# Will this change to a Trainium2 kernel pass its check?

The kernel runs 3 model parts in a row (fnetl, yuan, dsdec) on the 8 cores of one Trainium2 chip. It is written with Tile and Bass and kept as a source tree under src/, which a build step joins into one file. The check builds it, runs it in the instruction-level simulator with the race detector on, and compares the outputs with a reference. The source before the change passes.

## The change

~~~diff
--- a/src/dsdec/stage_enter.py
+++ b/src/dsdec/stage_enter.py
@@ -3,6 +3,7 @@
     nc, a, pe, act, dve = kit.nc, kit.arena, kit.pe, kit.act, kit.dve
     with kit.section("dsdec_enter") as s:
         half = KD // 2
+        kit.warm(s, 4, 3)
         for part in range(2):
             total = a.bank(part, 192)
             for r in range(8):
--- a/src/schedule.py
+++ b/src/schedule.py
@@ -54,10 +54,10 @@
 def dsdec(kit):
     nc, a, send = kit.nc, kit.arena, kit.exchange.send
     stage_cache.prepare_weights(kit)
+    stage_cache.turn_sequence(kit, 1)
     stage_enter.run(kit)
     stage_queries.run(kit)
     send(scatter(a["QS"][:], a["GQ"][:]))
-    stage_cache.turn_sequence(kit, 1)
     stage_cache.turn_sequence(kit, 2)
     stage_attend.run(kit)
     send(scatter(a["CS"][:], a["GC"][:]))
--- a/src/yuan/attend.py
+++ b/src/yuan/attend.py
@@ -103,16 +103,23 @@
     p.values_leave(1, full[1], dve, nc.vector)
     p.values_leave(2, full[2], dve, nc.vector)
     act.hold(nc.tensor, heads[0].raised[1])
-    turned = heads[0].turned_leave(heads[0].turn(), act, nc.scalar)
+    kit.warm(s, 5, 1)
+    full = heads[0].turn()
+    turned = heads[0].turned_leave(full, act, nc.scalar)
     heads[1].normalise()
+    act.hold(nc.tensor, heads[1].raised[1])
+    kit.warm(s, 0, 0.6)
     act.hold(nc.tensor, turned)
     for line, count in p.values_out:
         line.hold(nc.tensor, count)
     mixed = heads[0].mix()
-    turned = heads[1].turned_leave(heads[1].turn(), dve, nc.vector)
+    full = heads[1].turn()
+    turned = heads[1].turned_leave(full, dve, nc.vector)
+    kit.warm(s, 0, 0.6)
     pe.hold(nc.scalar, mixed)
     act.tick(nc.scalar.copy(a["MIX"][:, 0, :], a.bank(MIXED[0], T)))
     dve.hold(nc.tensor, turned)
     pe.hold(nc.scalar, heads[1].mix())
+    kit.warm(s, 0, 0.4)
     return act.tick(nc.scalar.copy(a["MIX"][:, 1, :], a.bank(MIXED[1], T)))
 
--- a/src/yuan/stage_attention.py
+++ b/src/yuan/stage_attention.py
@@ -5,7 +5,7 @@
 def run(kit):
     nc, a, pe, act, dve = kit.nc, kit.arena, kit.pe, kit.act, kit.dve
     with kit.section("yuan_attention") as s:
-        kit.warm(s, 7, 5)
+        kit.warm(s, 7, 8)
         mixed = attend.run(kit, s)
         kit.stream.feed(until="WDN", after=(pe, 2))
         act.hold(nc.tensor, mixed)
--- a/src/yuan/stage_ffn.py
+++ b/src/yuan/stage_ffn.py
@@ -10,7 +10,7 @@
         parts = [a[f"IN{part}"][:].rearrange("p r (k t) -> p r k t", k=KD // 2) for part in range(2)]
         made = []
         pool.tick(zero_tail(nc.gpsimd, a["HID"]))
-        kit.warm(s, 7, 5)
+        kit.warm(s, 7, 7)
         def products(m, part):
             first, count = FT[m]
             for k in range(KD // 2):
~~~

## Review

The change adds warm calls, moves turn_sequence(kit, 1) ahead of the enter stage, and adds a hold in the attention code. Where in src/ is warm defined and called, and where is turn_sequence defined and called?

~~~text
$ grep -rnE 'warm|turn_sequence' src
src/schedule.py:60:    stage_cache.turn_sequence(kit, 1)
src/schedule.py:61:    stage_cache.turn_sequence(kit, 2)
src/common/kit.py:20:    def warm(self, s, bank, microseconds):
src/fnetl/stage_ffn.py:82:        kit.warm(s, BIAS_BANK - 1, 5)
src/fnetl/stage_norm.py:15:        kit.warm(s, 3, 5)
src/dsdec/stage_cache.py:50:def turn_sequence(kit, b):
src/dsdec/stage_ffn.py:11:        kit.warm(s, 5, 4)
src/dsdec/stage_finish.py:7:        kit.warm(s, 4, 4)
src/yuan/stage_ffn.py:13:        kit.warm(s, 7, 5)
src/yuan/stage_attention.py:8:        kit.warm(s, 7, 5)
src/yuan/stage_norm.py:13:        kit.warm(s, 4, 5)
~~~

The grep showed warm defined at src/common/kit.py line 20 with seven present calls, and turn_sequence defined at src/dsdec/stage_cache.py line 50, called at src/schedule.py lines 60 and 61. What does warm write, on which bank, and with what ordering?

~~~text
$ cat -n src/common/kit.py | sed -n '1,25p'
1	from src.common.arena import Arena
2	from src.common.exchange import Exchange
3	from src.common.lines import Line
4	from src.common.section import Section
5	from src.common.stream import Stream
6	class Kit:
7	    def __init__(self, tc, ins, outs):
8	        self.tc, self.nc, self.ins, self.outs = tc, tc.nc, ins, outs
9	        nc = tc.nc
10	        self.pe = Line(tc, nc.tensor, "pe")
11	        self.act = Line(tc, nc.scalar, "act")
12	        self.dve = Line(tc, nc.vector, "dve")
13	        self.pool = Line(tc, nc.gpsimd, "pool")
14	        self.lines = (self.pe, self.act, self.dve, self.pool)
15	        self.arena = Arena(nc)
16	        self.stream = Stream(tc)
17	        self.exchange = Exchange(tc)
18	    def section(self, name):
19	        return Section(self, name)
20	    def warm(self, s, bank, microseconds):
21	        nc, zero = self.nc, self.arena["ZERO"]
22	        for _ in range(round(microseconds / 0.11)):
23	            ins = nc.tensor.matmul(self.arena.bank(bank, 256), zero[:, :128], zero[:], start=True, stop=True)
24	        self.pe.tick(ins)
25	        s.ends(self.pe, zero)
~~~

Kit.warm issues matmuls of tile ZERO into 256 columns of the bank, with no hold, ticks pe once and calls s.ends on ZERO. How do Line.tick and Line.hold count, and which value does hold wait for?

~~~text
$ cat -n src/common/lines.py | sed -n '1,13p'
1	class Line:
2	    def __init__(self, tc, engine, name):
3	        self.engine = engine
4	        self.sem = tc.alloc_semaphore(f"line_{name}")
5	        self.n = 0
6	    def tick(self, instruction):
7	        instruction.then_inc(self.sem, 1)
8	        self.n += 1
9	        return self.n
10	    def hold(self, engine, count=None):
11	        engine.wait_ge(self.sem, self.n if count is None else count)
12	    def chain(self):
13	        self.engine.wait_ge(self.sem, self.n)
~~~

Warm writes arena.bank(bank, 256). How does the arena place tiles and PSUM banks?

~~~text
$ cat -n src/common/arena.py | sed -n '1,33p'
1	from concourse import mybir
2	from src.common.plan import PLACES, REGIONS
3	BANK = 512
4	SIZE = {mybir.dt.bfloat16: 2, mybir.dt.float32: 4}
5	class Arena:
6	    def __init__(self, nc):
7	        self.nc, self.placed = nc, {}
8	        total = sum(REGIONS.values())
9	        nc.alloc_sbuf_tensor("arena", [128, total], mybir.dt.uint8, align_bytes=64)
10	        base = nc.sbuf_base - total
11	        self.start = {}
12	        for name, size in REGIONS.items():
13	            self.start[name] = base
14	            base += size
15	        self.touched = set()
16	        self.used = set()
17	        self.banks = [nc.alloc_psum_tensor(f"bank{i}", [128, BANK], mybir.dt.float32) for i in range(8)]
18	    def __getitem__(self, name):
19	        self.used.add(name)
20	        if name not in self.placed:
21	            region, offset, shape, dtype = PLACES[name]
22	            size = SIZE[dtype]
23	            for n in shape[1:]:
24	                size *= n
25	            assert offset + size <= REGIONS[region], (name, offset + size, REGIONS[region])
26	            self.placed[name] = self.nc.alloc_sbuf_tensor_at(name, list(shape), dtype, offset=self.start[region] + offset)
27	        return self.placed[name]
28	    def get(self, *names):
29	        return [self[name] for name in names]
30	    def bank(self, i, cols, *, rows=128, at=0, dtype=mybir.dt.float32):
31	        self.touched.add(i)
32	        whole = self.banks[i][:]
33	        return (whole if dtype == mybir.dt.float32 else whole.bitcast(dtype))[:rows, at : at + cols]
~~~

The arena takes its places from src/common/plan.py. Where in SBUF does the plan place the tiles of the dsdec stages?

~~~text
$ cat -n src/common/plan.py | sed -n '81,136p'
81	    "P": ("D", 5376, (128, 2, 3, 320), bf),
82	    "QK": ("D", 9216, (128, 4, 320), bf),
83	    "AB": ("D", 11776, (128, 2, 2, 320), bf),
84	    "MIX": ("D", 14336, (128, 2, 320), bf),
85	    "X2": ("W1", 0, (128, 16, 40), f32),
86	    "HT": ("W2", 0, (128, 16, 40), f32),
87	    "SQ2": ("W2", 2560, (128, 16, 40), bf),
88	    "H2T0": ("W2", 3840, (128, 8, 40), bf),
89	    "H2T1": ("W2", 4480, (128, 8, 40), bf),
90	    "HID": ("W6", 0, (128, 6, 320), bf),
91	    "SG": ("W9", 0, (128, 2, 320), bf),
92	    "Y1T": ("W8", 0, (128, 16, 40), bf),
93	    "Y1R": ("W11", 0, (128, 2048), bf),
94	    "XM": ("W11", 0, (128, 16, 24), bf),
95	    "P24": ("W7", 0, (128, 2, 8, 24), bf),
96	    "WG3": ("A", 0, (128, 16, 684), bf),
97	    "WU3": ("A", 21888, (128, 16, 684), bf),
98	    "LATT": ("B", 0, (128, 4, 3, 1024), bf),
99	    "ROTT": ("B", 24576, (128, 3, 1024), bf),
100	    "WQ3": ("D", 0, (128, 16, 384), bf),
101	    "WKV": ("D", 12288, (128, 16, 72), bf),
102	    "LAT": ("F", 0, (128, 3, 8, 512), bf),
103	    "ROT": ("F", 24576, (128, 3, 8, 64), bf),
104	    "WUK": ("H", 0, (128, 4, 256), bf),
105	    "WUV": ("H", 2048, (128, 4, 256), bf),
106	    "WUKT": ("B", 30720, (128, 2, 512), bf),
107	    "WO3": ("H", 4096, (128, 2, 2048), bf),
108	    "GX0": ("W2", 0, (128, 8, 192), bf),
109	    "GX1": ("W2", 3072, (128, 8, 192), bf),
110	    "X3T": ("W12", 0, (128, 16, 24), bf),
111	    "GO": ("OUT", 0, (128, 8, 384), bf),
112	    "X4": ("W1", 0, (128, 16, 24), f32),
113	    "HT3": ("W2", 0, (128, 16, 24), f32),
114	    "DR": ("W2", 0, (128, 576), f32),
115	    "SQ3": ("W2", 2560, (128, 16, 24), bf),
116	    "H3T": ("W2", 3840, (128, 16, 24), bf),
117	    "PR": ("W6", 0, (128, 1040), bf),
118	    "PRT": ("W6", 2080, (128, 9, 96), bf),
119	    "CTX": ("W6", 3808, (128, 512), bf),
120	    "OS": ("W7", 0, (128, 16, 24), bf),
121	    "Y2T": ("W8", 0, (128, 16, 24), bf),
122	    "SG3": ("W9", 0, (128, 6, 24), f32),
123	    "FS0": ("W9", 576, (128, 8, 24), bf),
124	    "FS1": ("W9", 960, (128, 8, 24), bf),
125	    "HID3": ("W9", 1344, (128, 6, 24), bf),
126	    "Y2R": ("W11", 0, (128, 2048), bf),
127	    "QS": ("W13", 0, (128, 8, 36), bf),
128	    "GQ": ("W13", 576, (128, 8, 36), bf),
129	    "CS": ("W13", 1152, (128, 8, 24), bf),
130	    "GC": ("W13", 1536, (128, 8, 24), bf),
131	    "QB": ("W13", 1920, (128, 4, 24), bf),
132	    "MX3": ("W13", 2112, (128, 2, 24), bf),
133	    "LNT": ("W13", 2208, (128, 5, 3), bf),
134	    "PD": ("W13", 2240, (128, 3), bf),
135	    "LNB": ("D", 14592, (128, 512), bf),
136	}
~~~

turn_sequence starts at line 50 of this file. Which tiles, banks and holds do turn_sequence and prepare_weights use?

~~~text
$ cat -n src/dsdec/stage_cache.py | sed -n '1,58p'
1	from concourse import mybir
2	from src.common.constants import IDENT, TURN_D
3	from src.common.layout import cols
4	from src.common.stream import Load
5	from src.dsdec.config import KC, TILES
6	ALU, BF = mybir.AluOpType, mybir.dt.bfloat16
7	def turn_tiles(kit, banks, jobs):
8	    nc, a, pe = kit.nc, kit.arena, kit.pe
9	    left = []
10	    for n, (dst, tiles, rows) in enumerate(jobs):
11	        if n >= len(banks):
12	            line, count = left[n - len(banks)]
13	            line.hold(nc.tensor, count)
14	        width = 128 * len(tiles)
15	        out = a.bank(banks[n % len(banks)], width, rows=rows, dtype=BF)
16	        for j, tile in enumerate(tiles):
17	            ins = nc.tensor.transpose(out[:, 128 * j : 128 * j + 128], tile, a["CB"][:, :128])
18	        line, engine = (kit.dve, nc.vector) if n % 2 else (kit.act, nc.scalar)
19	        copy = nc.vector.tensor_copy if n % 2 else nc.scalar.copy
20	        pe.hold(engine, pe.tick(ins))
21	        left.append((line, line.tick(copy(dst, out))))
22	def prepare_weights(kit):
23	    nc, a, pe, act, dve = kit.nc, kit.arena, kit.pe, kit.act, kit.dve
24	    with kit.section("dsdec_prepare") as s:
25	        nc.vector.memset(a["M3S"][:], 0.0)
26	        nc.vector.memset(a["QP"][:], 0.0)
27	        dve.tick(nc.vector.memset(a["QS"][:], 0.0))
28	        s.ends(dve, a["QS"])
29	        turn = nc.vector.tensor_scalar_mul(a["M3"][:64, 64:128], a["CB"][:64, TURN_D : TURN_D + 64], a["TURN3"][:64, 1:2])
30	        dve.tick(turn)
31	        dve.chain()
32	        m3, cos = a["M3"][:64, 0:64], a["TURN3"][:64, 0:1]
33	        rotation = nc.vector.scalar_tensor_tensor(m3, a["CB"][:64, IDENT : IDENT + 64], cos, a["M3"][:64, 64:128], ALU.mult, ALU.add)
34	        dve.hold(nc.scalar, dve.tick(rotation))
35	        kit.stream.aside(nc.scalar, [Load("M3S", a["M3S"], a["M3S"][8:72, :], m3)])
36	        s.at(kit.stream.side, kit.stream.side_count, (a["M3"],))
37	        jobs = [(a["WUKT"][:, h, :], [a["WUK"][:, k, 128 * h : 128 * h + 128] for k in range(KC)], 128) for h in range(2)]
38	        turn_tiles(kit, (0, 1, 2, 3), jobs + sequence_jobs(kit, 0))
39	        s.last()
40	        s.ends(pe, *a.get("WUK", "LAT", "ROT", "CB"))
41	        s.ends(act, *a.get("WUKT", "LATT", "ROTT"))
42	        s.ends(dve, *a.get("WUKT", "LATT", "ROTT", "QP", "M3", "M3S", "TURN3"))
43	        s.ends_all(pe, act, dve)
44	def sequence_jobs(kit, b):
45	    a, jobs = kit.arena, []
46	    for k in range(KC):
47	        tiles = [a["LAT"][:, b, t, cols(k)] for t in range(TILES)]
48	        jobs.append((a["LATT"][:, k, b, :], tiles, 128))
49	    return jobs + [(a["ROTT"][:64, b, :], [a["ROT"][:, b, t, :] for t in range(TILES)], 64)]
50	def turn_sequence(kit, b):
51	    a, pe, act, dve = kit.arena, kit.pe, kit.act, kit.dve
52	    with kit.section(f"dsdec_turn{b}") as s:
53	        turn_tiles(kit, (0, 1, 2, 3), sequence_jobs(kit, b))
54	        s.last()
55	        s.ends(pe, *a.get("LAT", "ROT", "CB"))
56	        s.ends(act, *a.get("LATT", "ROTT"))
57	        s.ends(dve, *a.get("LATT", "ROTT"))
58	        s.ends_all(pe, act, dve)
~~~

The change adds warm on bank 4 to the enter stage. Which banks and holds does the enter stage use?

~~~text
$ cat -n src/dsdec/stage_enter.py | sed -n '1,20p'
1	from src.dsdec.config import KD
2	def run(kit):
3	    nc, a, pe, act, dve = kit.nc, kit.arena, kit.pe, kit.act, kit.dve
4	    with kit.section("dsdec_enter") as s:
5	        half = KD // 2
6	        for part in range(2):
7	            total = a.bank(part, 192)
8	            for r in range(8):
9	                ins = nc.tensor.matmul(total, a["CB"][:, :128], a[f"GX{part}"][:, r, :], start=r == 0, stop=r == 7)
10	            line, engine = (act, nc.scalar) if part else (dve, nc.vector)
11	            copy = nc.scalar.copy if part else nc.vector.tensor_copy
12	            pe.hold(engine, pe.tick(ins))
13	            s.ends(pe, a[f"GX{part}"])
14	            x = a["X3T"][:, half * part : half * part + half, :]
15	            line.tick(copy(x, total.rearrange("p (m t) -> p m t", m=half)))
16	            s.ends(line, a["X3T"])
17	        kit.stream.feed(20, after=(pe, pe.n))
18	        s.last()
19	        s.ends(pe, a["CB"])
20	        s.ends_all(pe, act, dve)
~~~

Which banks, tiles and holds does the queries stage use, now that turn_sequence for sequence 1 stands before it?

~~~text
$ cat -n src/dsdec/stage_queries.py | sed -n '1,48p'
1	from concourse import mybir
2	from src.dsdec import small_norm
3	from src.dsdec.config import B, DOWN, KC, KD, SCALE
4	ACTF = mybir.ActivationFunctionType
5	def contract(kit, out, weights, first, count, moving):
6	    for k in range(KD):
7	        ins = kit.nc.tensor.matmul(out, weights[:, k, first : first + count], moving[:, k, :], start=k == 0, stop=k == KD - 1)
8	    return ins
9	def by_owner(block, b=3):
10	    return block.rearrange("p k (s b) -> p k s b", b=b)
11	def run(kit):
12	    nc, a, pe, act, dve = kit.nc, kit.arena, kit.pe, kit.act, kit.dve
13	    with kit.section("dsdec_queries") as s:
14	        x3, h = a["X3T"][:], a["H3T"]
15	        squared = act.tick(nc.scalar.activation(a["SQ3"][:], x3, ACTF.Square))
16	        dve.hold(nc.tensor, small_norm.run(kit, x3, "dsdec_g_a", a.bank(7, B), squared=squared))
17	        heads = a.bank(0, 4 * B).rearrange("p (j t) -> p j t", j=4)
18	        for j, (first, count) in enumerate(((0, 128), (192, 128), (128, 64), (320, 64))):
19	            ins = contract(kit, heads[:count, j, :], a["WQ3"], first, count, h)
20	        pe.hold(nc.scalar, pe.tick(ins))
21	        nc.scalar.copy(a["QB"][:, 0:2, :], heads[:, 0:2, :])
22	        raw = act.tick(nc.scalar.copy(a["QB"][:64, 2:4, :], heads[:64, 2:4, :]))
23	        down = a.bank(1, B, rows=DOWN)
24	        pe.hold(nc.vector, pe.tick(contract(kit, down, a["WKV"], 0, DOWN, h)))
25	        dve.tick(nc.vector.tensor_copy(a["QS"][:DOWN, :, 30:33], down.rearrange("p (s b) -> p s b", b=3)))
26	        act.hold(nc.tensor, raw)
27	        for head in range(2):
28	            latent = a.bank(2 + head, KC * B).rearrange("p (k t) -> p k t", k=KC)
29	            for k in range(KC):
30	                ins = nc.tensor.matmul(latent[:, k, :], a["WUKT"][:, head, 128 * k : 128 * k + 128], a["QB"][:, head, :], start=True, stop=True)
31	            line, engine = (dve, nc.vector) if head else (act, nc.scalar)
32	            scaled = nc.vector.tensor_scalar_mul if head else nc.scalar.mul
33	            pe.hold(engine, pe.tick(ins))
34	            out = a["QS"][:, :, 0:24].rearrange("p s (k b h) -> p k s b h", k=KC, h=2)[:, :, :, :, head]
35	            line.tick(scaled(out, by_owner(latent), SCALE))
36	        turned = a.bank(4, 2 * B, rows=64).rearrange("p (h t) -> p h t", h=2)
37	        for head in range(2):
38	            ins = nc.tensor.matmul(turned[:, head, :], a["M3"][:64, 0:64], a["QB"][:64, 2 + head, :], start=True, stop=True)
39	        pe.hold(nc.scalar, pe.tick(ins))
40	        out = a["QS"][:64, :, 24:30].rearrange("p s (b h) -> p h s b", h=2)
41	        act.tick(nc.scalar.mul(out, by_owner(turned), SCALE))
42	        s.ends(act, a["QS"])
43	        s.ends(dve, a["QS"])
44	        s.last()
45	        s.ends(pe, *a.get("SQ3", "ONES_B", "H3T", "WQ3", "WKV", "WUKT", "QB", "M3"))
46	        s.ends(act, *a.get("X3T", "SQ3", "LNR", "EPS", "QB"))
47	        s.ends(dve, *a.get("X3T", "HT3", "H3T", "LNR", "VECB"))
48	        s.ends_all(pe, act, dve)
~~~

The change adds four warm calls and one hold in this file. Who writes and reads banks 5 and 0 around them?

~~~text
$ cat -n src/yuan/attend.py | sed -n '1,80p'
1	from concourse import mybir
2	from src.common.constants import CAUSAL
3	from src.yuan.config import T, TT
4	from src.yuan.project import Projection, keys, queries
5	ACTF, ALU, AX = mybir.ActivationFunctionType, mybir.AluOpType, mybir.AxisListType
6	SCORES = ((4, 5, 6), (7, 0, 1))
7	TURNED, MIXED = (5, 6), (2, 3)
8	STARTS = (0, 320, 520)
9	class Head:
10	    def __init__(self, kit, head):
11	        self.kit, self.head = kit, head
12	        stat = kit.arena["STAT"][:, 16 + 16 * head : 32 + 16 * head]
13	        self.low, self.total, self.rate = (stat[:, 3 * j : 3 * j + 3] for j in range(3))
14	        self.scored, self.found, self.raised, self.scaled = [], [], [], []
15	    def weights(self, i):
16	        first, rows = TT[i]
17	        return self.kit.arena["P"][:rows, self.head, i, : first + rows]
18	    def score(self):
19	        kit, nc, a = self.kit, self.kit.nc, self.kit.arena
20	        k, q, ident = keys(kit, self.head), queries(kit, self.head), a["CB"]
21	        for i, (first, rows) in enumerate(TT):
22	            s = a.bank(SCORES[self.head][i], first + rows, rows=rows)
23	            nc.tensor.matmul(s, q[:, first : first + rows], k[:, : first + rows], start=True, stop=False)
24	            causal = ident[:rows, CAUSAL : CAUSAL + rows]
25	            ins = nc.tensor.matmul(s[:, first : first + rows], ident[:rows, :rows], causal, start=False, stop=True)
26	            self.scored.append(kit.pe.tick(ins))
27	    def maxima(self):
28	        kit, nc = self.kit, self.kit.nc
29	        for i, (first, rows) in enumerate(TT):
30	            kit.pe.hold(nc.vector, self.scored[i])
31	            s = kit.arena.bank(SCORES[self.head][i], first + rows, rows=rows)
32	            self.found.append(kit.dve.tick(nc.vector.tensor_reduce(self.low[:rows, i : i + 1], s, AX.X, ALU.max, negate=True)))
33	    def exponentials(self):
34	        kit, nc = self.kit, self.kit.nc
35	        for i, (first, rows) in enumerate(TT):
36	            kit.dve.hold(nc.scalar, self.found[i])
37	            s = kit.arena.bank(SCORES[self.head][i], first + rows, rows=rows)
38	            ins = nc.scalar.activation(
39	                self.weights(i), s, ACTF.Exp, bias=self.low[:rows, i : i + 1], accum_out=self.total[:rows, i : i + 1]
40	            )
41	            self.raised.append(kit.act.tick(ins))
42	    def normalise(self):
43	        kit, nc = self.kit, self.kit.nc
44	        for i, (_, rows) in enumerate(TT):
45	            kit.act.hold(nc.vector, self.raised[i])
46	            kit.dve.tick(nc.vector.reciprocal(self.rate[:rows, i : i + 1], self.total[:rows, i : i + 1]))
47	        for i, (_, rows) in enumerate(TT):
48	            kit.dve.hold(nc.vector, kit.dve.n - 2 + i if i == 0 else kit.dve.n)
49	            w = self.weights(i)
50	            self.scaled.append(kit.dve.tick(nc.vector.tensor_scalar_mul(w, w, self.rate[:rows, i : i + 1])))
51	    def turn(self):
52	        kit, nc, a = self.kit, self.kit.nc, self.kit.arena
53	        flat = a.bank(TURNED[self.head], 600, dtype=mybir.dt.bfloat16)
54	        for i, (first, rows) in enumerate(TT):
55	            kit.dve.hold(nc.tensor, self.scaled[i])
56	            for j in range(i + 1):
57	                at, cols = STARTS[j] + first - TT[j][0], TT[j][1]
58	                block = a["P"][:rows, self.head, i, TT[j][0] : TT[j][0] + cols]
59	                ins = nc.tensor.transpose(flat[:cols, at : at + rows], block, a["CB"][:rows, :rows])
60	        return kit.pe.tick(ins)
61	    def turned_leave(self, full, line, engine):
62	        kit, a = self.kit, self.kit.arena
63	        copy = kit.nc.scalar.copy if line is kit.act else kit.nc.vector.tensor_copy
64	        flat = a.bank(TURNED[self.head], 600, dtype=mybir.dt.bfloat16)
65	        kit.pe.hold(engine, full)
66	        for j, (first, rows) in enumerate(TT):
67	            ins = copy(a["PTT"][:rows, self.head, j, : T - first], flat[:rows, STARTS[j] : STARTS[j] + T - first])
68	        return line.tick(ins)
69	    def mix(self):
70	        a, out = self.kit.arena, self.kit.arena.bank(MIXED[self.head], T)
71	        for j, (first, rows) in enumerate(TT):
72	            v = a["V"][:rows, j, 128 * self.head : 128 * self.head + 128]
73	            ins = self.kit.nc.tensor.matmul(out[:, first:], v, a["PTT"][:rows, self.head, j, : T - first], start=j == 0, stop=j == 2)
74	        return self.kit.pe.tick(ins)
75	def run(kit, s):
76	    nc, a, pe, act, dve = kit.nc, kit.arena, kit.pe, kit.act, kit.dve
77	    p, heads = Projection(kit), [Head(kit, 0), Head(kit, 1)]
78	    p.raw(0)
79	    p.raw(1)
80	    p.turn(0)
~~~

The earlier lines showed that head 0 scores on banks 4, 5, 6 and head 1 on 7, 0, 1, with raised holding the counts of the exponentials. Does the run body fill heads[1].raised before the new hold, and what else stands on PE?

~~~text
$ cat -n src/yuan/attend.py | sed -n '75,117p'
75	def run(kit, s):
76	    nc, a, pe, act, dve = kit.nc, kit.arena, kit.pe, kit.act, kit.dve
77	    p, heads = Projection(kit), [Head(kit, 0), Head(kit, 1)]
78	    p.raw(0)
79	    p.raw(1)
80	    p.turn(0)
81	    p.raw(2)
82	    p.turn(1)
83	    p.raw(3)
84	    s.ends(pe, *a.get("GZ", "WK", "WQ"))
85	    p.turn(2)
86	    act.hold(nc.tensor, p.turned[1])
87	    heads[0].score()
88	    heads[0].maxima()
89	    heads[0].exponentials()
90	    p.turn(3)
91	    act.hold(nc.tensor, p.turned[3])
92	    dve.hold(nc.tensor, p.products[3])
93	    heads[1].score()
94	    heads[1].maxima()
95	    kit.pool.hold(nc.tensor, p.by_block)
96	    full = [p.values(0), p.values(1)]
97	    act.hold(nc.tensor, heads[0].raised[0])
98	    full.append(p.values(2))
99	    s.ends(pe, *a.get("GZC", "WV"))
100	    heads[0].normalise()
101	    heads[1].exponentials()
102	    p.values_leave(0, full[0], act, nc.scalar)
103	    p.values_leave(1, full[1], dve, nc.vector)
104	    p.values_leave(2, full[2], dve, nc.vector)
105	    act.hold(nc.tensor, heads[0].raised[1])
106	    turned = heads[0].turned_leave(heads[0].turn(), act, nc.scalar)
107	    heads[1].normalise()
108	    act.hold(nc.tensor, turned)
109	    for line, count in p.values_out:
110	        line.hold(nc.tensor, count)
111	    mixed = heads[0].mix()
112	    turned = heads[1].turned_leave(heads[1].turn(), dve, nc.vector)
113	    pe.hold(nc.scalar, mixed)
114	    act.tick(nc.scalar.copy(a["MIX"][:, 0, :], a.bank(MIXED[0], T)))
115	    dve.hold(nc.tensor, turned)
116	    pe.hold(nc.scalar, heads[1].mix())
117	    return act.tick(nc.scalar.copy(a["MIX"][:, 1, :], a.bank(MIXED[1], T)))
~~~

Which banks do the projection, raw, turn and values parts use, and which engine reads them?

~~~text
$ cat -n src/yuan/project.py | sed -n '1,57p'
1	from concourse import mybir
2	from src.common.constants import TURN_Y
3	from src.yuan.config import KZ, SCALE, T, TT
4	MULT = mybir.AluOpType.mult
5	ORDER = (("WK", 0), ("WQ", 0), ("WK", 1), ("WQ", 1))
6	RAW, TURNED, VALUES = (0, 1), (2, 3), (2, 3, 4)
7	class Projection:
8	    def __init__(self, kit):
9	        self.kit, a = kit, kit.arena
10	        self.z = a["GZ"][:].rearrange("p r (k t) -> p r k t", k=KZ)
11	        self.products, self.turns, self.turned, self.values_out = [], [], [], []
12	        by_block = a["GZC"][:].rearrange("p k (r t) -> p k r t", r=8)
13	        self.by_block = kit.pool.tick(kit.nc.gpsimd.tensor_copy(by_block, self.z.rearrange("p r k t -> p k r t")))
14	    def raw(self, j):
15	        kit, (name, head) = self.kit, ORDER[j]
16	        nc, a, pe, dve = kit.nc, kit.arena, kit.pe, kit.dve
17	        if j >= 2:
18	            dve.hold(nc.tensor, self.products[j - 2])
19	        out = a.bank(RAW[j % 2], T)
20	        for k in range(KZ):
21	            w = a[name][:, k, 128 * head : 128 * head + 128]
22	            ins = nc.tensor.matmul(out, w, self.z[:, :, k, :], start=k == 0, stop=k == KZ - 1)
23	        pe.hold(nc.vector, pe.tick(ins))
24	        if j >= 2:
25	            pe.hold(nc.vector, self.turns[j - 2])
26	        ab = a["AB"][:, j % 2]
27	        nc.vector.tensor_tensor(ab[:, 0, :], out, a["COS2"][:], MULT)
28	        self.products.append(dve.tick(nc.vector.tensor_tensor(ab[:, 1, :], out, a["SIN2"][:], MULT)))
29	    def turn(self, j):
30	        kit = self.kit
31	        nc, a, pe, act, dve = kit.nc, kit.arena, kit.pe, kit.act, kit.dve
32	        if j >= 2:
33	            act.hold(nc.tensor, self.turned[j - 2])
34	        dve.hold(nc.tensor, self.products[j])
35	        out, ab = a.bank(TURNED[j % 2], T), a["AB"][:, j % 2]
36	        nc.tensor.matmul(out, a["CB"][:, :128], ab[:, 0, :], start=True, stop=False)
37	        ins = nc.tensor.matmul(out, a["CB"][:, TURN_Y : TURN_Y + 128], ab[:, 1, :], start=False, stop=True)
38	        self.turns.append(pe.tick(ins))
39	        pe.hold(nc.scalar, self.turns[j])
40	        scale = SCALE if ORDER[j][0] == "WQ" else 1.0
41	        self.turned.append(act.tick(nc.scalar.mul(a["QK"][:, j, :], out, scale)))
42	    def values(self, i):
43	        kit, (first, count) = self.kit, TT[i]
44	        out = kit.arena.bank(VALUES[i], 256, rows=count)
45	        for k in range(KZ):
46	            z = kit.arena["GZC"][:, k, first : first + count]
47	            ins = kit.nc.tensor.matmul(out, z, kit.arena["WV"][:, k, :], start=k == 0, stop=k == KZ - 1)
48	        return kit.pe.tick(ins)
49	    def values_leave(self, i, full, line, engine):
50	        kit, count = self.kit, TT[i][1]
51	        copy = kit.nc.scalar.copy if line is kit.act else kit.nc.vector.tensor_copy
52	        kit.pe.hold(engine, full)
53	        self.values_out.append((line, line.tick(copy(kit.arena["V"][:count, i, :], kit.arena.bank(VALUES[i], 256, rows=count)))))
54	def keys(kit, head):
55	    return kit.arena["QK"][:, ORDER.index(("WK", head)), :]
56	def queries(kit, head):
57	    return kit.arena["QK"][:, ORDER.index(("WQ", head)), :]
~~~

What stands around the warm on bank 7 and after attend.run in the attention stage, and which counts of pe does it use?

~~~text
$ cat -n src/yuan/stage_attention.py | sed -n '1,22p'
1	from src.common import evacuate
2	from src.common.layout import cols
3	from src.yuan import attend
4	from src.yuan.config import KD, ROWS
5	def run(kit):
6	    nc, a, pe, act, dve = kit.nc, kit.arena, kit.pe, kit.act, kit.dve
7	    with kit.section("yuan_attention") as s:
8	        kit.warm(s, 7, 5)
9	        mixed = attend.run(kit, s)
10	        kit.stream.feed(until="WDN", after=(pe, 2))
11	        act.hold(nc.tensor, mixed)
12	        def product(m, out):
13	            for h in range(2):
14	                ins = nc.tensor.matmul(out, a["WO"][:, h, cols(m)], a["MIX"][:, h, :], start=h == 0, stop=h == 1)
15	            return ins
16	        evacuate.by_receiver(kit, s, KD, (4, 7, 0, 1, 5, 6), product, per_part=8, tokens=ROWS)
17	        s.last()
18	        s.ends(kit.pool, *a.get("GZ", "GZC"))
19	        s.ends(pe, *a.get("AB", "QK", "V", "P", "PTT", "MIX", "WO", "CB"))
20	        s.ends(act, *a.get("QK", "V", "P", "PTT", "MIX", "STAT"))
21	        s.ends(dve, *a.get("AB", "COS2", "SIN2", "V", "P", "PTT", "STAT"))
22	        s.ends_all(pe, act, dve)
~~~

Those lines close several points: raised of head 1 is filled at line 101 before the new hold, and within attend.run bank 0 had only raw and scores. Library code was not read. Does the check confirm a pass?

## Verdict

1. The change adds warm matmuls and ticks, one hold, and moves turn_sequence(kit, 1) before enter.
2. Bank 5, head 0 scores: maxima, then exponential read it; the new warm follows act.hold(raised[1]) at attend.py 105, and the exponential held found[1]. The transposes follow on PE. Closed.
3. Bank 0: raw readers precede head 1 scores (hold on products[3], line 92). The new hold on heads[1].raised[1] covers the exponential, which held found[1]. Mix uses banks 2 and 3, turn 5 and 6. Closed.
4. Deadlock from that hold: ACT issues these exponentials at line 101, before its copies; their scores and DVE steps precede it too. Closed.
5. Counts: the added hold uses a stored tick value, the added warms tick only pe, and normalise holds on the running count of dve; pe 2 in stage_attention follows the unchanged warm tick. In enter, feed uses pe.n, and warm ticks first. Closed.
6. Enter uses banks 0 and 1 beside warm on 4.
7. Moved turn: it writes LATT and ROTT (B) from LAT and ROT (F); enter and queries compute on K, W2, W12, W13, D and WUKT at B 30720, past ROTT's end 30720. Shared banks 0 to 3 are listed by ends_all. Closed.
8. The weightiest risk, bank 0 overwritten early, is guarded. Library internals were not read, likely harmless.

Forecast: passes.

## The check

~~~text
tile_stack_fnetl_yuan_dsdec.py: 41 modules, 1754 lines
Relative error of output 0 in the simulator: 2.731e-03
Relative error of output 1 in the simulator: 6.265e-03
Relative error of output 2 in the simulator: 7.225e-03
1 passed
~~~

## What the pass rests on

The check answered that the changed kernel passes, with three outputs inside tolerance. The weightiest guard named was the hold on heads[1].raised[1] ahead of the first warm on bank 0 in yuan/attend.py. Without that hold, do the warm matmuls and the exponential of head 1 on bank 0 conflict?

The added act.hold(nc.tensor, heads[1].raised[1]) in yuan/attend.py makes PE wait until ACT's exponential of head 1, row tile 1, has read its scores from bank 0. The warm behind it overwrites the first 256 columns of that bank with zeros. Without the hold, PE has waited for head 0's scaled counts on DVE and for head 0's raised[1] on ACT, and neither follows the head 1 exponentials. The warm write and the ACT read of bank 0 are then unordered.

~~~diff
--- a/src/yuan/attend.py
+++ b/src/yuan/attend.py
@@ -107,7 +107,6 @@
     full = heads[0].turn()
     turned = heads[0].turned_leave(full, act, nc.scalar)
     heads[1].normalise()
-    act.hold(nc.tensor, heads[1].raised[1])
     kit.warm(s, 0, 0.6)
     act.hold(nc.tensor, turned)
     for line, count in p.values_out:
~~~

The build should succeed and the simulator should report a PsumBankConflict in PSUM bank 0, between a PE matmul from kit.warm and the ACT exponential of head 1 in yuan_attention.

~~~text
tile_stack_fnetl_yuan_dsdec.py: 41 modules, 1753 lines
E   concourse.bass_interp.WorkerRaceCondition: Worker process crashed during simulation: 1 (exit code 1), 2 (exit code 1), 3 (exit code 1), 4 (exit code 1), 5 (exit code 1), 6 (exit code 1), 7 (exit code 1), 8 (exit code 1)
E   Worker 1 raised bass_rust.PsumBankConflict: PSUM bank conflict (core 0): PE WRITE(bank0) and the earlier Activation READ(bank0) both use PSUM bank 0, partitions 0-31, and nothing orders them: the earlier instruction is Activation instruction #83 and engine PE is only synchronized with Activation instructions through #81. Two engines may not access one 2048-byte PSUM bank within the same 32-partition quadrant at the same time, reads included and whether or not their bytes overlap (here partitions 0-119 on Activation and 0-127 on PE): the bank is one single-ported RAM per partition and the hardware does not arbitrate. On trn2 the NEFF runs to completion and NRT reports TRAINIUM_NC_ERROR_TYPE_PSUM_COLLISION (NRT_EXEC_COMPLETED_WITH_ERR, code 1004), a colliding read can return corrupted data and a colliding Activation or DVE write is mostly dropped; measured for every pairing of a PE write, an Activation read or write and a DVE read or write in one block, clean across quadrants and across banks. Order the two with a semaphore wait, or put them on different banks. (neuron-cc's schedul
E   Prior Instruction I-1501 : ACT Activation wait:S[line_pe]>=36 out=[dt.bfloat16@timed_kernel/P_1434_set+1280:[[1920, 120], [1, 240]], dt.float32@timed_kernel/STAT_503_set+36:[[64, 120], [1, 1]]] in=[dt.float32@bank0_set:[[512, 120], [1, 240]], dt.float32@timed_kernel/STAT_503_set+33:[[64, 120], [1, 1]], 1, 0] func=ActivationFunctionType.Exp  update:S[line_act]++1 layer=timed_kernel
E   Current Instruction I-1547 :  PE Matmult out=[dt.float32@bank0_set:[[512, 128], [1, 256]]] in=[dt.bfloat16@timed_kernel/ZERO_175_set:[[256, 128], [1, 256]], dt.bfloat16@timed_kernel/ZERO_175_set:[[256, 128], [1, 128]]] start_tensor_calc=True stop_tensor_calc=True tile_size=(128, 128) tile_position=(0, 0)  layer=timed_kernel
E   Prior READ AP: PhysicalAccessPattern(ap=[[512, 120], [1, 240]], offset=0, dtype=dt.float32, dynamic_ap_info=None, memref='bank0', memsetref='bank0_set', shape_register=None, bass_ap=None)
E   Current WRITE AP: PhysicalAccessPattern(ap=[[512, 128], [1, 256]], offset=0, dtype=dt.float32, dynamic_ap_info=None, memref='bank0', memsetref='bank0_set', shape_register=None, bass_ap=None)
E   Prior Instruction Traceback:
E     File "test_sim_stack_fnetl_yuan_dsdec.py", line 1161, in test_tile_stack_fnetl_yuan_dsdec
E       _rtest()
E     File "test_sim_stack_fnetl_yuan_dsdec.py", line 867, in test_tile_stack_fnetl_yuan_dsdec
E       _ret = tile_stack_fnetl_yuan_dsdec_kernel(tc, ins, outs)
E     File "src/main.py:5, in tile_stack_fnetl_yuan_dsdec_kernel
E       schedule__run(tc, ins, outs)
E     File "src/schedule.py:25, in schedule__run
E       schedule__yuan(kit)
E     File "src/schedule.py:45, in schedule__yuan
E       yuan_stage_attention__run(kit)
E     File "src/yuan/stage_attention.py:9, in yuan_stage_attention__run
E       mixed = yuan_attend__run(kit, s)
E     File "src/yuan/attend.py:101, in yuan_attend__run
E       heads[1].exponentials()
E     File "src/yuan/attend.py:38, in exponentials
E       ins = nc.scalar.activation(
E   Current Instruction Traceback:
E     File "test_sim_stack_fnetl_yuan_dsdec.py", line 1161, in test_tile_stack_fnetl_yuan_dsdec
E       _rtest()
E     File "test_sim_stack_fnetl_yuan_dsdec.py", line 867, in test_tile_stack_fnetl_yuan_dsdec
E       _ret = tile_stack_fnetl_yuan_dsdec_kernel(tc, ins, outs)
E     File "src/main.py:5, in tile_stack_fnetl_yuan_dsdec_kernel
E       schedule__run(tc, ins, outs)
E     File "src/schedule.py:25, in schedule__run
E       schedule__yuan(kit)
E     File "src/schedule.py:45, in schedule__yuan
E       yuan_stage_attention__run(kit)
E     File "src/yuan/stage_attention.py:9, in yuan_stage_attention__run
E       mixed = yuan_attend__run(kit, s)
E     File "src/yuan/attend.py:110, in yuan_attend__run
E       kit.warm(s, 0, 0.6)
E     File "src/common/kit.py:23, in warm
E       ins = nc.tensor.matmul(self.arena.bank(bank, 256), zero[:, :128], zero[:], start=True, stop=True)
E   (The other workers' errors are in this exception's `raised`, and on stderr.)
1 failed
~~~

## Why

In src/yuan/attend.py, the added hold on heads[1].raised[1] makes PE wait on semaphore line_act until ACT's exponential of head 1, row tile 1, has read bank 0, before the first added warm on that bank writes it. With that hold alone removed, the run failed with PsumBankConflict on this pair: PE was synchronized with ACT only through instruction #81, and the read was #83. The runs do not isolate the added warms on banks 4 and 5, the later ones on bank 0, the longer warms or the moved turn_sequence(kit, 1).

In these runs, a PE warm matmul into bank 0 failed when nothing ordered it after ACT's exponential reading that bank, and the version in which PE first held that exponential's count passed.

Read before the verdict: src/common/kit.py:1-25, src/common/lines.py:1-13, src/common/arena.py:1-33, src/common/plan.py:81-136, src/dsdec/stage_cache.py:1-58, src/dsdec/stage_enter.py:1-20, src/dsdec/stage_queries.py:1-48, src/yuan/attend.py:1-80, src/yuan/attend.py:75-117, src/yuan/project.py:1-57, src/yuan/stage_attention.py:1-22.
